# Will this change to a Trainium2 kernel pass its check?

The kernel runs 3 model parts in a row (gptneo, yuan, nllbd) on the 8 cores of one Trainium2 chip. It is written with Tile and Bass and kept as a source tree under src/, which a build step joins into one file. The check builds it, runs it in the instruction-level simulator with the race detector on, and compares the outputs with a reference. The source before the change passes.

## The change

~~~diff
--- /dev/null
+++ b/src/common/evac.py
@@ -0,0 +1,16 @@
+from src.common.names import ACT, OP
+def copy(k, engine, out, tile):
+    return engine.activation(out, tile, ACT.Copy) if engine is k.act else engine.tensor_copy(out, tile)
+def affine(k, engine, out, tile, gain, bias):
+    if engine is k.act:
+        return engine.activation(out, tile, ACT.Identity, bias=bias, scale=gain)
+    return engine.tensor_scalar(out, tile, gain, bias, op0=OP.mult, op1=OP.add)
+def plus(k, engine, out, tile, bias):
+    if engine is k.act:
+        return engine.activation(out, tile, ACT.Identity, bias=bias)
+    return engine.tensor_scalar(out, tile, bias, None, op0=OP.add)
+def relu(k, engine, out, tile, bias):
+    if engine is k.act:
+        return engine.activation(out, tile, ACT.Relu, bias=bias)
+    return engine.tensor_scalar(out, tile, bias, 0.0, op0=OP.add, op1=OP.max)
+
--- a/src/common/softmax.py
+++ b/src/common/softmax.py
@@ -1,4 +1,10 @@
-from src.common.names import ACT
-def exp(k, out, scores, shift, scale, total, sem):
-    k.act.activation(out, scores, ACT.Exp, bias=shift, scale=scale, accum_out=total).then_inc(sem, 1)
+from src.common.names import ACT, OP
+def shift(k, out, scores, sem):
+    k.dve.reduce_max(out, scores, axis=k.x_axis, negate=True).then_inc(sem, 1)
+def exp(k, out, scores, shift, total, sem):
+    k.act.activation(out, scores, ACT.Exp, bias=shift, accum_out=total).then_inc(sem, 1)
+def inverse(k, total, sem):
+    k.dve.reciprocal(total, total).then_inc(sem, 1)
+def diagonal(k, out, unit, column, sem, other=None):
+    k.dve.tensor_scalar(out, unit, column, other, op0=OP.mult, **({"op1": OP.mult} if other is not None else {})).then_inc(sem, 1)
 
--- a/src/gptneo/down.py
+++ b/src/gptneo/down.py
@@ -1,5 +1,5 @@
-from src.common import exchange
-from src.common.names import ACT, LOAD, RING
+from src.common import evac, exchange
+from src.common.names import LOAD, RING
 from src.gptneo import config
 def emit(k):
     at, sem = k.at, k.sem
@@ -15,13 +15,10 @@
             if j == 7:
                 mm.then_inc(sem["down_pe"], 1)
     for n in range(4):
+        engine, done = ((k.act, sem["down_act"]), (k.dve, sem["down_dve"]))[n % 2]
         out = at["part"][:, 2 * n : 2 * n + 2, :].rearrange("p a c -> p (a c)")
-        if n % 2 == 0:
-            k.act.wait_ge(sem["down_pe"], n + 1)
-            k.act.activation(out, k.psum["down1"][n][:, :], ACT.Copy).then_inc(sem["down_act"], 1)
-        else:
-            k.dve.wait_ge(sem["down_pe"], n + 1)
-            k.dve.tensor_copy(out, k.psum["down1"][n][:, :]).then_inc(sem["down_dve"], 1)
+        engine.wait_ge(sem["down_pe"], n + 1)
+        evac.copy(k, engine, out, k.psum["down1"][n][:, :]).then_inc(done, 1)
     k.pool.wait_ge(sem["down_act"], 2)
     k.pool.wait_ge(sem["down_dve"], 2)
     exchange.scatter(k, at["parts"][:, :, :], at["part"][:, :, :], "got_parts")
--- a/src/gptneo/norm.py
+++ b/src/gptneo/norm.py
@@ -1,5 +1,5 @@
-from src.common import consts, norms
-from src.common.names import ACT, LOAD, OP
+from src.common import consts, evac, norms
+from src.common.names import LOAD
 from src.gptneo import config
 def emit(k):
     at, sem = k.at, k.sem
@@ -20,17 +20,11 @@
             k.bf16("turn1", t // 4)[:, t % 4 * 128 : t % 4 * 128 + 128], at["h"][:, t * 128 : t * 128 + 128], at["ident"][:, :]
         ).then_inc(sem["n1_pe"], 1)
     for q in range(4):
-        if q % 2 == 0:
-            k.act.wait_ge(sem["n1_dve"], 12)
-            k.act.wait_ge(sem["n1_pe"], 5 + 4 * q)
-        else:
-            k.dve.wait_ge(sem["n1_dve"], 12)
-            k.dve.wait_ge(sem["n1_pe"], 5 + 4 * q)
+        engine, done = ((k.act, sem["n1_act"]), (k.dve, sem["n1_dve"]))[q % 2]
+        engine.wait_ge(sem["n1_dve"], 12)
+        engine.wait_ge(sem["n1_pe"], 5 + 4 * q)
         for t in range(4 * q, 4 * q + 4):
-            out, tile = at["ht"][:, t, :], k.bf16("turn1", q)[:, t % 4 * 128 : t % 4 * 128 + 128]
+            tile = k.bf16("turn1", q)[:, t % 4 * 128 : t % 4 * 128 + 128]
             gain, bias = at["gb"][:, t : t + 1], at["gb"][:, 16 + t : 17 + t]
-            if q % 2 == 0:
-                k.act.activation(out, tile, ACT.Identity, bias=bias, scale=gain).then_inc(sem["n1_act"], 1)
-            else:
-                k.dve.tensor_scalar(out, tile, gain, bias, op0=OP.mult, op1=OP.add).then_inc(sem["n1_dve"], 1)
+            evac.affine(k, engine, at["ht"][:, t, :], tile, gain, bias).then_inc(done, 1)
 
--- a/src/nllbd/attend.py
+++ b/src/nllbd/attend.py
@@ -1,5 +1,4 @@
-from src.common import exchange, pe, softmax
-from src.common.names import ACT, OP
+from src.common import evac, exchange, pe, softmax
 def emit(k, u, qt, kt, values, bias, mixt, mixes, arrived):
     at, sem, keys = k.at, k.sem, kt.shape[1]
     d, a, p0, d0, a0 = sem["at_dve"], sem["at_act"], 6 * u, 8 * u, 3 * u
@@ -14,24 +13,24 @@
     for h in range(2):
         shift, tot, scores = at["shift3"][:, h : h + 1], at["tot3"][:, h : h + 1], banks[h][:, 0:keys]
         k.dve.wait_ge(sem["at_pe"], p0 + h + 1)
-        k.dve.reduce_max(shift, scores, axis=k.x_axis, negate=True).then_inc(d, 1)
+        softmax.shift(k, shift, scores, d)
         k.act.wait_ge(d, d0 + h + 1)
-        softmax.exp(k, at["p3"][:, h, 0:keys], scores, shift, 1.0, tot, a)
+        softmax.exp(k, at["p3"][:, h, 0:keys], scores, shift, tot, a)
     for h in range(2):
         tot = at["tot3"][:, h : h + 1]
         k.dve.wait_ge(a, a0 + h + 1)
-        k.dve.reciprocal(tot, tot).then_inc(d, 1)
+        softmax.inverse(k, tot, d)
         k.dve.wait_ge(d, d0 + 2 * h + 3)
-        k.dve.tensor_scalar(at["inv3"][:, h, :], at["ident"][:, :], tot, None, op0=OP.mult).then_inc(d, 1)
+        softmax.diagonal(k, at["inv3"][:, h, :], at["ident"][:, :], tot, d)
         k.pe.wait_ge(d, d0 + 2 * h + 4)
         for j in range(keys // 128):
             tile = k.psum["weights"][h][:, j * 128 : j * 128 + 128]
             mm = k.pe.matmul(tile, at["p3"][:, h, j * 128 : j * 128 + 128], at["inv3"][:, h, :])
         mm.then_inc(sem["at_pe"], 1)
     k.act.wait_ge(sem["at_pe"], p0 + 3)
-    k.act.activation(at["pt3"][:, 0, 0:keys], k.psum["weights"][0][:, 0:keys], ACT.Copy).then_inc(a, 1)
+    evac.copy(k, k.act, at["pt3"][:, 0, 0:keys], k.psum["weights"][0][:, 0:keys]).then_inc(a, 1)
     k.dve.wait_ge(sem["at_pe"], p0 + 4)
-    k.dve.tensor_copy(at["pt3"][:, 1, 0:keys], k.psum["weights"][1][:, 0:keys]).then_inc(d, 1)
+    evac.copy(k, k.dve, at["pt3"][:, 1, 0:keys], k.psum["weights"][1][:, 0:keys]).then_inc(d, 1)
     for h in range(2):
         if h == 0:
             k.pe.wait_ge(a, a0 + 3)
@@ -40,7 +39,7 @@
         pairs = [(v[:, 64 * h : 64 * h + 64], at["pt3"][:, h, j * 128 : j * 128 + 128]) for j, v in enumerate(values)]
         pe.chain(k, k.psum["mix3"][0][64 * h : 64 * h + 64, 0:128], pairs, tile_position=(0, 64 * h)).then_inc(sem["at_pe"], 1)
     k.dve.wait_ge(sem["at_pe"], p0 + 6)
-    k.dve.tensor_scalar(mixt, k.psum["mix3"][0][:, 0:128], bias, None, op0=OP.add).then_inc(d, 1)
+    evac.plus(k, k.dve, mixt, k.psum["mix3"][0][:, 0:128], bias).then_inc(d, 1)
     k.pool.wait_ge(d, d0 + 8)
     exchange.gather_rows(k, mixes, mixt, arrived)
 
--- a/src/nllbd/memory.py
+++ b/src/nllbd/memory.py
@@ -1,5 +1,5 @@
-from src.common import pe
-from src.common.names import ACT, LOAD, RING
+from src.common import evac, pe
+from src.common.names import LOAD, RING
 from src.nllbd import config, vectors
 def turn(k):
     at, sem = k.at, k.sem
@@ -11,19 +11,16 @@
         pe.transposes(k, k.bf16("mem", a % 2), [at["mem"][:, a, t::8] for t in range(8)]).then_inc(sem["mem_pe"], 1)
         out = at["memt"][:, :, a * 128 : a * 128 + 128]
         tile = k.bf16("mem", a % 2).rearrange("p (t n) -> p t n", t=8)
-        if a % 2:
-            k.dve.wait_ge(sem["mem_pe"], a + 1)
-            k.dve.tensor_copy(out, tile).then_inc(sem["mem_dve"], 1)
-        else:
-            k.act.wait_ge(sem["mem_pe"], a + 1)
-            k.act.activation(out, tile, ACT.Copy).then_inc(sem["mem_act"], 1)
+        engine, done = ((k.act, sem["mem_act"]), (k.dve, sem["mem_dve"]))[a % 2]
+        engine.wait_ge(sem["mem_pe"], a + 1)
+        evac.copy(k, engine, out, tile).then_inc(done, 1)
 def keys(k):
     at, sem, bank = k.at, k.sem, k.psum["mem_keys"][0][:, 0:384]
     k.pe.wait_ge(sem["mem_act"], 2)
     k.pe.wait_ge(sem["mem_dve"], 1)
     pe.chain(k, bank, [(at["w_ck"][:, t, :], at["memt"][:, t, :]) for t in range(8)]).then_inc(sem["mem_pe"], 1)
     k.act.wait_ge(sem["mem_pe"], 4)
-    k.act.activation(at["kct"][:, :], bank, ACT.Identity, bias=vectors.own(k, "b_ck")).then_inc(sem["mem_act"], 1)
+    evac.plus(k, k.act, at["kct"][:, :], bank, vectors.own(k, "b_ck")).then_inc(sem["mem_act"], 1)
 def values(k):
     at, sem, bank = k.at, k.sem, k.psum["mem_values"][0]
     for a in range(3):
@@ -31,5 +28,5 @@
         mm = pe.chain(k, bank[:, a * 128 : a * 128 + 128], pairs)
     mm.then_inc(sem["mem_pe"], 1)
     k.act.wait_ge(sem["mem_pe"], 5)
-    k.act.activation(at["vc"][:, :], bank[:, 0:384], ACT.Copy).then_inc(sem["mem_act"], 1)
+    evac.copy(k, k.act, at["vc"][:, :], bank[:, 0:384]).then_inc(sem["mem_act"], 1)
 
--- a/src/nllbd/mlp.py
+++ b/src/nllbd/mlp.py
@@ -1,5 +1,5 @@
-from src.common import exchange, pe
-from src.common.names import ACT, LOAD, OP, RING
+from src.common import evac, exchange, pe
+from src.common.names import LOAD, RING
 from src.nllbd import config, norm
 def up(k):
     at, sem = k.at, k.sem
@@ -17,12 +17,9 @@
     for j in range(4):
         out, pre = at["hidt3"][:, j * 128 : j * 128 + 128], k.psum["hid3"][j % 2][:, j // 2 * 128 : j // 2 * 128 + 128]
         b = at["up3t"][:, j : j + 1]
-        if j % 2 == 0:
-            k.act.wait_ge(sem["mlp_pe"], 3)
-            k.act.activation(out, pre, ACT.Relu, bias=b).then_inc(sem["mlp_act"], 1)
-        else:
-            k.dve.wait_ge(sem["mlp_pe"], 4)
-            k.dve.tensor_scalar(out, pre, b, 0.0, op0=OP.add, op1=OP.max).then_inc(sem["mlp_dve"], 1)
+        engine, done = ((k.act, sem["mlp_act"]), (k.dve, sem["mlp_dve"]))[j % 2]
+        engine.wait_ge(sem["mlp_pe"], 3 + j % 2)
+        evac.relu(k, engine, out, pre, b).then_inc(done, 1)
 def down(k):
     at, sem = k.at, k.sem
     for i in range(config.DOWN_LOADS, config.DOWN_LOADS + 2):
@@ -35,10 +32,9 @@
             mm = pe.chain(k, k.psum["down3"][n][:, :], [pair], start=t == 0, stop=t == 3)
         mm.then_inc(sem["mlp_pe"], 1)
     part = at["part3"][:, :, :].rearrange("p r c -> p (r c)")
-    k.act.wait_ge(sem["mlp_pe"], 5)
-    k.act.activation(part[:, 0:512], k.psum["down3"][0][:, :], ACT.Copy).then_inc(sem["mlp_act"], 1)
-    k.dve.wait_ge(sem["mlp_pe"], 6)
-    k.dve.tensor_copy(part[:, 512:1024], k.psum["down3"][1][:, :]).then_inc(sem["mlp_dve"], 1)
+    for n, (engine, done) in enumerate(((k.act, sem["mlp_act"]), (k.dve, sem["mlp_dve"]))):
+        engine.wait_ge(sem["mlp_pe"], 5 + n)
+        evac.copy(k, engine, part[:, 512 * n : 512 * n + 512], k.psum["down3"][n][:, :]).then_inc(done, 1)
     k.pool.wait_ge(sem["mlp_act"], 3)
     k.pool.wait_ge(sem["mlp_dve"], 3)
     exchange.scatter(k, at["parts3"][:, :, :], at["part3"][:, :, :], "got_parts3")
--- a/src/nllbd/norm.py
+++ b/src/nllbd/norm.py
@@ -1,5 +1,5 @@
-from src.common import exchange, norms, pe
-from src.common.names import ACT, BF16, OP
+from src.common import evac, exchange, norms, pe
+from src.common.names import BF16
 from src.nllbd import config
 CHAIN = 5
 ORDER = 0, 4, 1, 5, 2, 6, 3, 7
@@ -15,15 +15,13 @@
     for part in range(2):
         tiles = [at["h3"][:, t::8] for t in range(4 * part, 4 * part + 4)]
         pe.transposes(k, k.bf16("turn3", part), tiles).then_inc(sem["ln_pe"], 1)
-    k.act.wait_ge(sem["ln_pe"], 2 * u + 1)
-    k.dve.wait_ge(sem["ln_pe"], 2 * u + 2)
     for t in range(8):
-        out, tile = at["ht3"][:, t, :], k.bf16("turn3", t // 4)[:, t % 4 * 128 : t % 4 * 128 + 128]
-        gain, shift = at["gb3f"][:, 2 * u, t : t + 1], at["gb3f"][:, 2 * u + 1, t : t + 1]
-        if t < 4:
-            k.act.activation(out, tile, ACT.Identity, bias=shift, scale=gain).then_inc(sem["ln_act"], 1)
-        else:
-            k.dve.tensor_scalar(out, tile, gain, shift, op0=OP.mult, op1=OP.add).then_inc(sem["ln_dve"], 1)
+        engine, ready = ((k.act, sem["ln_act"]), (k.dve, sem["ln_dve"]))[t // 4]
+        if t % 4 == 0:
+            engine.wait_ge(sem["ln_pe"], 2 * u + t // 4 + 1)
+        tile = k.bf16("turn3", t // 4)[:, t % 4 * 128 : t % 4 * 128 + 128]
+        gain, bias = at["gb3f"][:, 2 * u, t : t + 1], at["gb3f"][:, 2 * u + 1, t : t + 1]
+        evac.affine(k, engine, at["ht3"][:, t, :], tile, gain, bias).then_inc(ready, 1)
 def wait_tile(k, u, t):
     k.pe.wait_ge(k.sem["ln_act" if t < 4 else "ln_dve"], 4 * u + t % 4 + 1)
 
--- a/src/nllbd/project.py
+++ b/src/nllbd/project.py
@@ -1,4 +1,5 @@
-from src.common.names import ACT, LOAD, OP, RING
+from src.common import evac
+from src.common.names import LOAD, RING
 from src.nllbd import config, norm, vectors
 def own(k):
     at, sem = k.at, k.sem
@@ -11,16 +12,13 @@
             mm = k.pe.matmul(k.psum["proj"][c][:, 0:128], lhst, rhs, start=n == 0, stop=n == 7)
             if n == 7:
                 mm.then_inc(sem["proj_pe"], 1)
+    q, kt, v = (bank[:, 0:128] for bank in k.psum["proj"])
     k.act.wait_ge(sem["proj_pe"], 1)
-    k.act.activation(
-        at["qkt"][:, 0:128], k.psum["proj"][0][:, 0:128], ACT.Identity, bias=vectors.own(k, "b_q"), scale=config.SCALE
-    ).then_inc(sem["proj_act"], 1)
+    evac.affine(k, k.act, at["qkt"][:, 0:128], q, config.SCALE, vectors.own(k, "b_q")).then_inc(sem["proj_act"], 1)
     k.dve.wait_ge(sem["proj_pe"], 2)
-    k.dve.tensor_scalar(
-        at["qkt"][:, 128:256], k.psum["proj"][1][:, 0:128], vectors.own(k, "b_k"), None, op0=OP.add
-    ).then_inc(sem["proj_dve"], 1)
+    evac.plus(k, k.dve, at["qkt"][:, 128:256], kt, vectors.own(k, "b_k")).then_inc(sem["proj_dve"], 1)
     k.act.wait_ge(sem["proj_pe"], 3)
-    k.act.activation(at["v3"][:, :], k.psum["proj"][2][:, 0:128], ACT.Copy).then_inc(sem["proj_act"], 1)
+    evac.copy(k, k.act, at["v3"][:, :], v).then_inc(sem["proj_act"], 1)
 def cross(k):
     at, sem, i = k.at, k.sem, config.ATT_LOADS + 3
     k.pe.wait_ge(sem[f"ring{i % RING}"], LOAD * (i // RING + 1))
@@ -29,7 +27,6 @@
         mm = k.pe.matmul(k.psum["proj"][0][:, 0:128], at["w_att"][:, 3, t, :], at["ht3"][:, t, :], start=n == 0, stop=n == 7)
     mm.then_inc(sem["proj_pe"], 1)
     k.act.wait_ge(sem["proj_pe"], 4)
-    k.act.activation(
-        at["qct"][:, :], k.psum["proj"][0][:, 0:128], ACT.Identity, bias=vectors.own(k, "b_cq"), scale=config.SCALE
-    ).then_inc(sem["proj_act"], 1)
+    q = k.psum["proj"][0][:, 0:128]
+    evac.affine(k, k.act, at["qct"][:, :], q, config.SCALE, vectors.own(k, "b_cq")).then_inc(sem["proj_act"], 1)
 
--- a/src/yuan/keys.py
+++ b/src/yuan/keys.py
@@ -1,5 +1,5 @@
-from src.common import pe
-from src.common.names import ACT, LOAD, RING
+from src.common import evac, pe
+from src.common.names import LOAD, RING
 from src.yuan import config
 def emit(k, n):
     at, sem, i, bank = k.at, k.sem, config.KEY_LOADS[n // 2], k.bf16("keys", n % 4)
@@ -10,10 +10,7 @@
     pe.transposes(k, bank, tiles).then_inc(sem["kt_pe"], 1)
     out = at["kt"][:, n, :].rearrange("p (c r s) -> p c r s", c=8, r=8)
     tile = bank.rearrange("p (r c s) -> p c r s", c=8, r=8)
-    if n % 2:
-        k.dve.wait_ge(sem["kt_pe"], n + 1)
-        k.dve.tensor_copy(out, tile).then_inc(sem["kt_dve"], 1)
-    else:
-        k.act.wait_ge(sem["kt_pe"], n + 1)
-        k.act.activation(out, tile, ACT.Copy).then_inc(sem["kt_act"], 1)
+    engine, done = ((k.act, sem["kt_act"]), (k.dve, sem["kt_dve"]))[n % 2]
+    engine.wait_ge(sem["kt_pe"], n + 1)
+    evac.copy(k, engine, out, tile).then_inc(done, 1)
 
--- a/src/yuan/soft.py
+++ b/src/yuan/soft.py
@@ -9,18 +9,18 @@
     k.dve.wait_ge(sem["rot_dve"], rotate.SCORE)
     for h in range(2):
         k.dve.wait_ge(sem["sc_pe"], h + 1)
-        k.dve.reduce_max(col("shift", h), scores[h], axis=k.x_axis).then_inc(d, 1)
+        softmax.shift(k, col("shift", h), scores[h], d)
     for h in range(2):
         k.dve.wait_ge(d, h + 1)
-        k.dve.tensor_scalar(col("shift", h), col("shift", h), col("s_new", h), -1.0, op0=OP.max, op1=OP.mult).then_inc(d, 1)
+        k.dve.tensor_scalar(col("shift", h), col("s_new", h), -1.0, col("shift", h), op0=OP.mult, op1=OP.min).then_inc(d, 1)
     for h in range(2):
         k.act.wait_ge(d, h + 3)
-        softmax.exp(k, at[f"p{h}"][:, :], scores[h], col("shift", h), 1.0, col("sum", h), a)
+        softmax.exp(k, at[f"p{h}"][:, :], scores[h], col("shift", h), col("sum", h), a)
         k.act.activation(col("p_new", h), col("s_new", h), ACT.Exp, bias=col("shift", h)).then_inc(a, 1)
     k.dve.wait_ge(a, 4)
     k.dve.tensor_tensor(at["tot"][:, :], at["sum"][:, :], at["p_new"][:, :], OP.add).then_inc(d, 1)
     k.dve.wait_ge(d, 5)
-    k.dve.reciprocal(at["tot"][:, :], at["tot"][:, :]).then_inc(d, 1)
+    softmax.inverse(k, at["tot"][:, :], d)
     k.dve.wait_ge(d, 6)
     for h in range(2):
         out = at["pn"][:, :].rearrange("p (r h s) -> p h r s", r=8, h=2)[:, h, :, :]
@@ -33,7 +33,5 @@
     for c in range(8):
         k.dve.tensor_scalar(at["pd"][:, c, :], at["pt"][:, :], at["own8"][:, c : c + 1], None, op0=OP.mult).then_inc(d, 1)
     for h in range(2):
-        k.dve.tensor_scalar(
-            at[f"diag{h}"][:, :], at["unperm"][:, :], col("p_new", h), col("tot", h), op0=OP.mult, op1=OP.mult
-        ).then_inc(d, 1)
+        softmax.diagonal(k, at[f"diag{h}"][:, :], at["unperm"][:, :], col("p_new", h), d, col("tot", h))
 
--- a/src/yuan/values.py
+++ b/src/yuan/values.py
@@ -1,4 +1,5 @@
-from src.common.names import ACT, LOAD, RING
+from src.common import evac
+from src.common.names import LOAD, RING
 from src.yuan import config, soft
 def emit(k):
     at, sem = k.at, k.sem
@@ -22,5 +23,5 @@
         )
     mm.then_inc(sem["pv_pe"], 1)
     k.act.wait_ge(sem["pv_pe"], 1)
-    k.act.activation(at["mixt"][:, :], k.psum["mix"][0][:, 0:256], ACT.Copy).then_inc(sem["mix_act"], 1)
+    evac.copy(k, k.act, at["mixt"][:, :], k.psum["mix"][0][:, 0:256]).then_inc(sem["mix_act"], 1)
 
~~~

## Review

Nothing has been run yet; the change moves evacuation copies into a new evac.py and reshapes softmax.py. Which files of src exist, so that each changed helper and its callers can be followed?

~~~text
$ wc -l src/*
    1 src/NAME
  206 src/build.py
   71 src/common/arena.py
   30 src/common/banks.py
   11 src/common/bias.py
   32 src/common/consts.py
    8 src/common/exchange.py
   17 src/common/kit.py
    4 src/common/names.py
   18 src/common/norms.py
   12 src/common/pe.py
   11 src/common/semaphores.py
    3 src/common/softmax.py
   11 src/common/stream.py
    5 src/common/vectors.py
   14 src/gptneo/config.py
   27 src/gptneo/down.py
   34 src/gptneo/finish.py
   26 src/gptneo/load.py
   35 src/gptneo/norm.py
    8 src/gptneo/plan.py
   33 src/gptneo/up.py
   13 src/main.py
   45 src/nllbd/attend.py
   18 src/nllbd/config.py
   14 src/nllbd/finish.py
   29 src/nllbd/load.py
   34 src/nllbd/memory.py
   27 src/nllbd/merge.py
   44 src/nllbd/mlp.py
   28 src/nllbd/norm.py
   31 src/nllbd/plan.py
   34 src/nllbd/project.py
   25 src/nllbd/vectors.py
  120 src/schedule.py
   19 src/yuan/config.py
   18 src/yuan/keys.py
   17 src/yuan/load.py
   26 src/yuan/output.py
    9 src/yuan/plan.py
   31 src/yuan/project.py
   41 src/yuan/rotate.py
   17 src/yuan/scores.py
   38 src/yuan/soft.py
   25 src/yuan/values.py
   15 src/yuan/vectors.py
 1335 total
~~~

The listing shows src/common/evac.py absent before the change. Does kit.py make k.act one stable object, as "engine is k.act" in evac.py needs?

~~~text
$ cat -n src/common/kit.py | sed -n '1,17p'
1	from concourse import mybir
2	from src.common import arena, banks, names, semaphores
3	class Kit:
4	    def __init__(self, tc, ins, outs):
5	        self.tc, self.nc, self.ins, self.outs = tc, tc.nc, ins, outs
6	        self.pe, self.act, self.dve = tc.nc.tensor, tc.nc.scalar, tc.nc.vector
7	        self.pool, self.sp = tc.nc.gpsimd, tc.nc.sync
8	        self.x_axis = mybir.AxisListType.X
9	        self.sem = {n: tc.alloc_semaphore(n, fresh=True) for n in semaphores.ALL}
10	        self.bank = [tc.nc.alloc_psum_tensor(f"bank{i}", [128, 512], names.F32) for i in range(8)]
11	        self.psum = {n: [self.bank[i] for i in numbers] for n, numbers in banks.PLAN.items()}
12	        self.core = None
13	        self.at = {n: arena.place(tc.nc, n, *spot) for n, spot in arena.spots().items()}
14	    def bf16(self, name, i=0):
15	        return self.psum[name][i][:, :].bitcast(names.BF16)
16	    def flat(self, name):
17	        return self.at[name][:, :, :].rearrange("p a c -> p (a c)")
~~~

kit.py line 6 binds k.act once, so the identity test in evac.py holds. In src/yuan/soft.py, which waits, counts and operands surround the rewritten shift lines?

~~~text
$ cat -n src/yuan/soft.py | sed -n '1,38p'
1	from src.common import softmax
2	from src.common.names import ACT, OP
3	from src.yuan import rotate
4	EXPANDED, DIAGONAL = 17, 19
5	def emit(k):
6	    at, sem, d, a = k.at, k.sem, k.sem["soft_dve"], k.sem["soft_act"]
7	    col = lambda name, h: at[name][:, h : h + 1]
8	    scores = [bank[:, 0:128] for bank in k.psum["scores"]]
9	    k.dve.wait_ge(sem["rot_dve"], rotate.SCORE)
10	    for h in range(2):
11	        k.dve.wait_ge(sem["sc_pe"], h + 1)
12	        k.dve.reduce_max(col("shift", h), scores[h], axis=k.x_axis).then_inc(d, 1)
13	    for h in range(2):
14	        k.dve.wait_ge(d, h + 1)
15	        k.dve.tensor_scalar(col("shift", h), col("shift", h), col("s_new", h), -1.0, op0=OP.max, op1=OP.mult).then_inc(d, 1)
16	    for h in range(2):
17	        k.act.wait_ge(d, h + 3)
18	        softmax.exp(k, at[f"p{h}"][:, :], scores[h], col("shift", h), 1.0, col("sum", h), a)
19	        k.act.activation(col("p_new", h), col("s_new", h), ACT.Exp, bias=col("shift", h)).then_inc(a, 1)
20	    k.dve.wait_ge(a, 4)
21	    k.dve.tensor_tensor(at["tot"][:, :], at["sum"][:, :], at["p_new"][:, :], OP.add).then_inc(d, 1)
22	    k.dve.wait_ge(d, 5)
23	    k.dve.reciprocal(at["tot"][:, :], at["tot"][:, :]).then_inc(d, 1)
24	    k.dve.wait_ge(d, 6)
25	    for h in range(2):
26	        out = at["pn"][:, :].rearrange("p (r h s) -> p h r s", r=8, h=2)[:, h, :, :]
27	        k.dve.tensor_scalar(
28	            out, at[f"p{h}"][:, :].rearrange("p (r s) -> p r s", r=8), col("tot", h), None, op0=OP.mult
29	        ).then_inc(d, 1)
30	    k.dve.wait_ge(d, 8)
31	    k.dve.transpose(at["pt"][:, :], at["pn"][:, :]).then_inc(d, 1)
32	    k.dve.wait_ge(d, 9)
33	    for c in range(8):
34	        k.dve.tensor_scalar(at["pd"][:, c, :], at["pt"][:, :], at["own8"][:, c : c + 1], None, op0=OP.mult).then_inc(d, 1)
35	    for h in range(2):
36	        k.dve.tensor_scalar(
37	            at[f"diag{h}"][:, :], at["unperm"][:, :], col("p_new", h), col("tot", h), op0=OP.mult, op1=OP.mult
38	        ).then_inc(d, 1)
~~~

soft.py lines 12 to 15 keep counts d 1 to 4. Open hazards: proj bank count in the new unpacking, operand form of the min instruction, negate, exp scale default, s_new order. How many banks does proj hold in banks.py?

~~~text
$ cat -n src/common/banks.py | sed -n '1,30p'
1	PLAN = {
2	    "gain1": (4,),
3	    "turn1": (0, 1, 2, 3),
4	    "hid1": (4, 5),
5	    "down1": (0, 1, 2, 3),
6	    "turns": (2,),
7	    "columns": (3,),
8	    "y0": (0,),
9	    "y0t": (1,),
10	    "keys": (4, 5, 6, 7),
11	    "qkv": (3, 0, 1),
12	    "qt": (2,),
13	    "scores": (0, 1),
14	    "mix": (2,),
15	    "y1": (3,),
16	    "turn3": (6, 7),
17	    "proj": (0, 1, 2),
18	    "scores_own": (3, 0),
19	    "weights": (6, 7),
20	    "mix3": (1,),
21	    "mem": (6, 7),
22	    "merge": (4,),
23	    "mem_keys": (2,),
24	    "mem_values": (0,),
25	    "scores_mem": (3, 2),
26	    "hid3": (0, 1),
27	    "down3": (2, 3),
28	    "y2": (6,),
29	    "awake": (5,),
30	}
~~~

banks.py line 17 gives proj three banks, so the unpacking fits. Does src/schedule.py depend on the text or function names of the emitted lines, so that moved waits or a new helper file could change what it accepts?

~~~text
$ cat -n src/schedule.py | sed -n '1,80p'
1	from src.common import bias, consts, exchange, pe, stream
2	from src.common.names import ACT, BF16
3	from src.gptneo import down, finish, load, norm, up
4	from src.nllbd import attend, memory, merge, mlp, plan, project as nllbd_project
5	from src.nllbd import config as nllbd
6	from src.nllbd import finish as nllbd_finish
7	from src.nllbd import load as nllbd_load
8	from src.nllbd import norm as nllbd_norm
9	from src.nllbd import vectors as nllbd_vectors
10	from src.yuan import keys, output, project, rotate, scores, soft, values, vectors
11	from src.yuan import config as yuan
12	from src.yuan import load as yuan_load
13	def gptneo_layer(k):
14	    stream.batch(k, "rows", load.rows(k), k.act)
15	    stream.batch(k, "small", load.small(k), k.act)
16	    keys_values = yuan_load.keys(k) + yuan_load.values(k)
17	    stream.feed(k, 0, load.up(k) + load.down(k))
18	    stream.feed(k, yuan.KEY_LOADS[0], keys_values[:4], ahead=2)
19	    w_qk = [(*pair, None) for c in range(2) for pair in yuan_load.projection(k, c)]
20	    stream.feed(k, yuan.W_LOADS, w_qk, ahead=3)
21	    stream.feed(k, yuan.KEY_LOADS[4], keys_values[4:])
22	    stream.feed(k, nllbd.ATT_LOADS, [load for i in range(3) for load in nllbd_load.projection(k, i)])
23	    consts.make(k)
24	    k.act.wait_ge(k.sem["boot"], consts.BOOT)
25	    consts.table(k, ACT.Gelu_apprx_tanh)
26	    norm.emit(k)
27	    stream.batch(k, "cos", yuan_load.small(k), k.pool)
28	    stream.batch(k, "small3", nllbd_load.small(k), k.pool)
29	    load.own_columns(k)
30	    consts.later(k)
31	    up.emit(k)
32	    consts.table(k, ACT.Exp)
33	    down.emit(k)
34	    stream.batch(k, "w_v", yuan_load.projection(k, 2), k.act)
35	    vectors.emit(k)
36	    nllbd_vectors.emit(k)
37	    for n in range(4):
38	        keys.emit(k, n)
39	    finish.emit(k)
40	    for n in range(4, yuan.EARLY):
41	        keys.emit(k, n)
42	def yuan_layer(k):
43	    project.emit(k)
44	    rotate.emit(k)
45	    bias.make(k)
46	    consts.causal(k, nllbd.NEG)
47	    stream.batch(k, "w_o", yuan_load.w_o(k), k.pool)
48	    exchange.gather(k, k.at["y0_all"][:, :, :], k.at["y0"][:, :], "got_y0")
49	    for n in range(yuan.EARLY, 34):
50	        if n < 32:
51	            keys.emit(k, n)
52	        for m in range(min(2 * (n - yuan.EARLY), n - 2), min(2 * (n - yuan.EARLY) + 2, n - 1)):
53	            scores.emit(k, m)
54	    soft.emit(k)
55	    values.emit(k)
56	    output.emit(k)
57	def attention(k):
58	    at, sem = k.at, k.sem
59	    stream.feed(k, nllbd.ATT_LOADS + 3, nllbd_load.attention(k) + nllbd_load.mlp(k))
60	    nllbd_load.own_columns(k)
61	    k.pe.wait_ge(sem["causal"], 2)
62	    nllbd_norm.emit(k, 0, at["y1_all"], "got_y1")
63	    nllbd_project.own(k)
64	    k.pe.wait_ge(sem["proj_act"], 2)
65	    k.pe.wait_ge(sem["proj_dve"], 1)
66	    attend.emit(
67	        k, 0, at["qkt"][:, 0:128], at["qkt"][:, 128:256], [at["v3"]], nllbd_vectors.own(k, "b_v"),
68	        at["mixt3"][:, :], at["mixes3"][:, :, :], "got_mix3",
69	    )
70	    memory.turn(k)
71	    pe.warm(k, 2)
72	    merge.emit(k, 0, at["mixes3"], "got_mix3")
73	    memory.keys(k)
74	    pe.warm(k, 2)
75	    k.pe.wait_ge(sem["got_x2"], exchange.ALL)
76	    memory.values(k)
77	    nllbd_norm.emit(k, 1, at["all_x2"], "got_x2")
78	    nllbd_project.cross(k)
79	    k.pe.wait_ge(sem["proj_act"], 3)
80	    k.pe.wait_ge(sem["mem_act"], 4)
~~~

schedule.py, as far as printed, calls functions by name, passes tiles and itself waits on semaphores; no printed line reads the text of the emitted lines. In rotate.py, which lines write s_new and tag rot_dve, and does SCORE cover the write that the rewritten min instruction reads?

~~~text
$ cat -n src/yuan/rotate.py | sed -n '1,41p'
1	from src.common.names import OP
2	SPREAD, SCORE = 9, 13
3	def products(k, bank, rs, t1, t2):
4	    at, d = k.at, k.sem["rot_dve"]
5	    x = bank[:, 0:256].rearrange("p (h t e) -> p h t e", h=2, t=2)
6	    cos = at["cos"][:, :].unsqueeze(1).broadcast_to([128, 2, 128])
7	    sin = at["sin"][:, :].unsqueeze(1).broadcast_to([128, 2, 64])
8	    k.dve.scalar_tensor_tensor(t1, bank[:, 0:256].rearrange("p (h e) -> p h e", h=2), rs, cos, OP.mult, OP.mult).then_inc(d, 1)
9	    k.dve.scalar_tensor_tensor(t2[:, :, 0, :], x[:, :, 1, :], rs, sin, OP.mult, OP.mult).then_inc(d, 1)
10	    k.dve.scalar_tensor_tensor(t2[:, :, 1, :], x[:, :, 0, :], rs, sin, OP.mult, OP.mult).then_inc(d, 1)
11	def halves(k, out, t1, t2):
12	    d = k.sem["rot_dve"]
13	    k.dve.tensor_tensor(out[:, :, 0, :], t1[:, :, 0, :], t2[:, :, 0, :], OP.subtract).then_inc(d, 1)
14	    k.dve.tensor_tensor(out[:, :, 1, :], t1[:, :, 1, :], t2[:, :, 1, :], OP.add).then_inc(d, 1)
15	def emit(k):
16	    at, sem, d = k.at, k.sem, k.sem["rot_dve"]
17	    split = lambda name: at[name][:, :].rearrange("p (h t e) -> p h t e", h=2, t=2)
18	    k.dve.wait_ge(sem["vec_dve"], 3)
19	    k.dve.wait_ge(sem["rms"], 4)
20	    k.dve.wait_ge(sem["qkv_pe"], 1)
21	    products(k, k.psum["qkv"][0], at["rsq"][:, 0:1], at["turn1"][:, :].rearrange("p (h e) -> p h e", h=2), split("turn2"))
22	    k.dve.wait_ge(d, 3)
23	    halves(k, split("q16"), split("turn1"), split("turn2"))
24	    k.pe.wait_ge(d, 5)
25	    for h in range(2):
26	        k.pe.transpose(
27	            k.bf16("qt")[:, h * 128 : h * 128 + 128], at["q16"][:, h * 128 : h * 128 + 128], at["ident"][:, :]
28	        ).then_inc(sem["qt_pe"], 1)
29	    k.dve.wait_ge(sem["qkv_pe"], 2)
30	    products(k, k.psum["qkv"][1], at["rs"][:, 0:1], at["turn3"][:, :].rearrange("p (h e) -> p h e", h=2), split("turn4"))
31	    k.dve.wait_ge(sem["qt_pe"], 2)
32	    k.dve.wait_ge(sem["spread"], 1)
33	    k.dve.tensor_copy(at["spread"][:, :, 0::33], k.bf16("qt")[:, 0:256].rearrange("p (w m) -> p w m", m=32)).then_inc(d, 1)
34	    k.dve.wait_ge(d, 8)
35	    halves(k, split("turn1"), split("turn3"), split("turn4"))
36	    k.dve.wait_ge(d, 11)
37	    k.dve.tensor_tensor(at["turn2"][:, :], at["q16"][:, :], at["turn1"][:, :], OP.mult).then_inc(d, 1)
38	    k.dve.wait_ge(d, 12)
39	    k.dve.tensor_reduce(
40	        at["s_new"][:, :], at["turn2"][:, :].rearrange("p (h e) -> p h e", h=2), axis=k.x_axis, op=OP.add
41	    ).then_inc(d, 1)
~~~

The five increments of rotate.py 8 to 14, twice, with those of lines 33, 37 and 41 make SCORE 13 after line 41. Does negate apply the sign to the reduced result or to the inputs, which decides the new shift in soft.py? In attend.py, which locals, waits and counts stand beside the replaced calls?

~~~text
$ cat -n src/nllbd/attend.py | sed -n '1,45p'
1	from src.common import exchange, pe, softmax
2	from src.common.names import ACT, OP
3	def emit(k, u, qt, kt, values, bias, mixt, mixes, arrived):
4	    at, sem, keys = k.at, k.sem, kt.shape[1]
5	    d, a, p0, d0, a0 = sem["at_dve"], sem["at_act"], 6 * u, 8 * u, 3 * u
6	    banks = k.psum["scores_mem" if u else "scores_own"]
7	    for h in range(2):
8	        rows, out = slice(64 * h, 64 * h + 64), banks[h][:, 0:keys]
9	        mm = pe.chain(k, out, [(qt[rows, :], kt[rows, :])], stop=u == 1, tile_position=(64 * h, 0))
10	        if u == 0:
11	            mm = pe.chain(k, out, [(at["ident"][:, :], at["causal"][:, :])], start=False)
12	        mm.then_inc(sem["at_pe"], 1)
13	    pe.warm(k, 3 + u)
14	    for h in range(2):
15	        shift, tot, scores = at["shift3"][:, h : h + 1], at["tot3"][:, h : h + 1], banks[h][:, 0:keys]
16	        k.dve.wait_ge(sem["at_pe"], p0 + h + 1)
17	        k.dve.reduce_max(shift, scores, axis=k.x_axis, negate=True).then_inc(d, 1)
18	        k.act.wait_ge(d, d0 + h + 1)
19	        softmax.exp(k, at["p3"][:, h, 0:keys], scores, shift, 1.0, tot, a)
20	    for h in range(2):
21	        tot = at["tot3"][:, h : h + 1]
22	        k.dve.wait_ge(a, a0 + h + 1)
23	        k.dve.reciprocal(tot, tot).then_inc(d, 1)
24	        k.dve.wait_ge(d, d0 + 2 * h + 3)
25	        k.dve.tensor_scalar(at["inv3"][:, h, :], at["ident"][:, :], tot, None, op0=OP.mult).then_inc(d, 1)
26	        k.pe.wait_ge(d, d0 + 2 * h + 4)
27	        for j in range(keys // 128):
28	            tile = k.psum["weights"][h][:, j * 128 : j * 128 + 128]
29	            mm = k.pe.matmul(tile, at["p3"][:, h, j * 128 : j * 128 + 128], at["inv3"][:, h, :])
30	        mm.then_inc(sem["at_pe"], 1)
31	    k.act.wait_ge(sem["at_pe"], p0 + 3)
32	    k.act.activation(at["pt3"][:, 0, 0:keys], k.psum["weights"][0][:, 0:keys], ACT.Copy).then_inc(a, 1)
33	    k.dve.wait_ge(sem["at_pe"], p0 + 4)
34	    k.dve.tensor_copy(at["pt3"][:, 1, 0:keys], k.psum["weights"][1][:, 0:keys]).then_inc(d, 1)
35	    for h in range(2):
36	        if h == 0:
37	            k.pe.wait_ge(a, a0 + 3)
38	        else:
39	            k.pe.wait_ge(d, d0 + 7)
40	        pairs = [(v[:, 64 * h : 64 * h + 64], at["pt3"][:, h, j * 128 : j * 128 + 128]) for j, v in enumerate(values)]
41	        pe.chain(k, k.psum["mix3"][0][64 * h : 64 * h + 64, 0:128], pairs, tile_position=(0, 64 * h)).then_inc(sem["at_pe"], 1)
42	    k.dve.wait_ge(sem["at_pe"], p0 + 6)
43	    k.dve.tensor_scalar(mixt, k.psum["mix3"][0][:, 0:128], bias, None, op0=OP.add).then_inc(d, 1)
44	    k.pool.wait_ge(d, d0 + 8)
45	    exchange.gather_rows(k, mixes, mixt, arrived)
~~~

attend.py line 17 uses negate already. In mlp.py, do the indices and wait counts of the old branches equal those of the new loops, including the one that replaces lines 38 to 41?

~~~text
$ cat -n src/nllbd/mlp.py | sed -n '1,44p'
1	from src.common import exchange, pe
2	from src.common.names import ACT, LOAD, OP, RING
3	from src.nllbd import config, norm
4	def up(k):
5	    at, sem = k.at, k.sem
6	    for i in range(config.UP_LOADS, config.UP_LOADS + 2):
7	        k.pe.wait_ge(sem[f"ring{i % RING}"], LOAD * (i // RING + 1))
8	    for n, t in enumerate(norm.ORDER):
9	        norm.wait_tile(k, 2, t)
10	        for j in range(4):
11	            mm = k.pe.matmul(
12	                k.psum["hid3"][j % 2][:, j // 2 * 128 : j // 2 * 128 + 128], at["w_up3"][:, t, j * 128 : j * 128 + 128],
13	                at["ht3"][:, t, :], start=n == 0 and j < 2, stop=n == 7 and j >= 2, skip_group_check=True,
14	            )
15	            if n == 7:
16	                mm.then_inc(sem["mlp_pe"], 1)
17	    for j in range(4):
18	        out, pre = at["hidt3"][:, j * 128 : j * 128 + 128], k.psum["hid3"][j % 2][:, j // 2 * 128 : j // 2 * 128 + 128]
19	        b = at["up3t"][:, j : j + 1]
20	        if j % 2 == 0:
21	            k.act.wait_ge(sem["mlp_pe"], 3)
22	            k.act.activation(out, pre, ACT.Relu, bias=b).then_inc(sem["mlp_act"], 1)
23	        else:
24	            k.dve.wait_ge(sem["mlp_pe"], 4)
25	            k.dve.tensor_scalar(out, pre, b, 0.0, op0=OP.add, op1=OP.max).then_inc(sem["mlp_dve"], 1)
26	def down(k):
27	    at, sem = k.at, k.sem
28	    for i in range(config.DOWN_LOADS, config.DOWN_LOADS + 2):
29	        k.pe.wait_ge(sem[f"ring{i % RING}"], LOAD * (i // RING + 1))
30	    for n in range(2):
31	        for t in range(4):
32	            if n == 0:
33	                k.pe.wait_ge(sem["mlp_dve" if t % 2 else "mlp_act"], t // 2 + 1)
34	            pair = (at["hidt3"][:, t * 128 : t * 128 + 128], at["w_down3"][:, t, 512 * n : 512 * n + 512])
35	            mm = pe.chain(k, k.psum["down3"][n][:, :], [pair], start=t == 0, stop=t == 3)
36	        mm.then_inc(sem["mlp_pe"], 1)
37	    part = at["part3"][:, :, :].rearrange("p r c -> p (r c)")
38	    k.act.wait_ge(sem["mlp_pe"], 5)
39	    k.act.activation(part[:, 0:512], k.psum["down3"][0][:, :], ACT.Copy).then_inc(sem["mlp_act"], 1)
40	    k.dve.wait_ge(sem["mlp_pe"], 6)
41	    k.dve.tensor_copy(part[:, 512:1024], k.psum["down3"][1][:, :]).then_inc(sem["mlp_dve"], 1)
42	    k.pool.wait_ge(sem["mlp_act"], 3)
43	    k.pool.wait_ge(sem["mlp_dve"], 3)
44	    exchange.scatter(k, at["parts3"][:, :, :], at["part3"][:, :, :], "got_parts3")
~~~

mlp.py keeps banks and counts. In nllbd/norm.py the wait of the DVE engine moves behind four ACT instructions: which waits and instructions stand around it?

~~~text
$ cat -n src/nllbd/norm.py | sed -n '1,28p'
1	from src.common import exchange, norms, pe
2	from src.common.names import ACT, BF16, OP
3	from src.nllbd import config
4	CHAIN = 5
5	ORDER = 0, 4, 1, 5, 2, 6, 3, 7
6	def emit(k, u, rows, arrived):
7	    at, sem, done = k.at, k.sem, CHAIN * u
8	    k.dve.wait_ge(sem[arrived], exchange.ALL)
9	    k.dve.bn_aggr(at["mv3"][:, :], rows[:, 0:8, 64:70]).then_inc(sem["ln"], 1)
10	    norms.rstd(k, at["rstd3"][:, :], at["mv3"][:, 1:2], config.EPS, sem["ln"], done + 1)
11	    pieces = [rows[:, 4 * n : 4 * n + 4, 0:64].bitcast(BF16) for n in range(2)]
12	    norms.centre(k, at["h3"], pieces, at["mv3"], at["rstd3"][:, 0:1], sem["ln"], done + 3)
13	    pe.warm(k, (5, 0, 5)[u])
14	    k.pe.wait_ge(sem["ln"], done + 5)
15	    for part in range(2):
16	        tiles = [at["h3"][:, t::8] for t in range(4 * part, 4 * part + 4)]
17	        pe.transposes(k, k.bf16("turn3", part), tiles).then_inc(sem["ln_pe"], 1)
18	    k.act.wait_ge(sem["ln_pe"], 2 * u + 1)
19	    k.dve.wait_ge(sem["ln_pe"], 2 * u + 2)
20	    for t in range(8):
21	        out, tile = at["ht3"][:, t, :], k.bf16("turn3", t // 4)[:, t % 4 * 128 : t % 4 * 128 + 128]
22	        gain, shift = at["gb3f"][:, 2 * u, t : t + 1], at["gb3f"][:, 2 * u + 1, t : t + 1]
23	        if t < 4:
24	            k.act.activation(out, tile, ACT.Identity, bias=shift, scale=gain).then_inc(sem["ln_act"], 1)
25	        else:
26	            k.dve.tensor_scalar(out, tile, gain, shift, op0=OP.mult, op1=OP.add).then_inc(sem["ln_dve"], 1)
27	def wait_tile(k, u, t):
28	    k.pe.wait_ge(k.sem["ln_act" if t < 4 else "ln_dve"], 4 * u + t % 4 + 1)
~~~

nllbd/norm.py keeps banks and counts. Is OP the library's AluOpType, and what is NEG?

~~~text
$ grep -rnE 'AluOpType|NEG\b|OP\.min|SCALE|OP\.max' src
src/nllbd/config.py:4:EPS, SCALE, NEG = 1e-05, 0.125, -1e30
src/nllbd/mlp.py:25:            k.dve.tensor_scalar(out, pre, b, 0.0, op0=OP.add, op1=OP.max).then_inc(sem["mlp_dve"], 1)
src/nllbd/project.py:16:        at["qkt"][:, 0:128], k.psum["proj"][0][:, 0:128], ACT.Identity, bias=vectors.own(k, "b_q"), scale=config.SCALE
src/nllbd/project.py:33:        at["qct"][:, :], k.psum["proj"][0][:, 0:128], ACT.Identity, bias=vectors.own(k, "b_cq"), scale=config.SCALE
src/nllbd/vectors.py:22:        k.dve.tensor_scalar(col, col, config.SCALE, None, op0=OP.mult).then_inc(sem["vec_dve"], 1)
src/schedule.py:46:    consts.causal(k, nllbd.NEG)
src/common/names.py:3:OP, ACT = mybir.AluOpType, mybir.ActivationFunctionType
src/yuan/soft.py:15:        k.dve.tensor_scalar(col("shift", h), col("shift", h), col("s_new", h), -1.0, op0=OP.max, op1=OP.mult).then_inc(d, 1)
src/yuan/config.py:4:EPS, SCALE = 1e-06, 0.088388348
src/yuan/project.py:15:    k.dve.tensor_scalar(at["rsq"][:, :], at["rs"][:, :], config.SCALE, None, op0=OP.mult).then_inc(sem["rms"], 1)
~~~

names.py line 3 binds OP to AluOpType. In arena.py, where do shift, s_new, sum, tot and p_new lie, and can another live tile share bytes with shift while the reordered write and read of soft.py happen?

~~~text
$ cat -n src/common/arena.py | sed -n '1,71p'
1	from math import prod
2	from src.common.names import BF16, F32
3	BASE, END = 16512, 229344
4	A = BASE
5	B = A + 65536
6	D = B + 65536
7	E = D + 24576
8	LANES = (
9	    (A, 65536, (("w_up", [128, 16, 1024], BF16), ("w_down", [128, 8, 2048], BF16))),
10	    (B + 40960, 24576, (
11	        ("x", [128, 2048], BF16), ("h", [128, 2048], BF16), ("ht", [128, 16, 128], BF16),
12	        ("hidt", [128, 8, 128], BF16), ("part", [128, 8, 256], BF16), ("parts", [128, 8, 256], BF16),
13	        ("b_up", [1, 1024], BF16),
14	    )),
15	    (B + 40960, 512, (("y0sq", [128, 256], BF16),)),
16	    (A, 65536, (("kv", [128, 32, 1024], BF16),)),
17	    (B, 65536, (("kt", [128, 32, 1024], BF16),)),
18	    (B, 2048, (("gb3", [6, 1024], BF16),)),
19	    (D, 24576, (("w_qkv", [128, 3, 8, 512], BF16),)),
20	    (B + 32768, 1024, (("gb_rows", [32, 128], BF16), ("x_own", [128, 256], BF16))),
21	    (D, 24576, (("pick", [8, 8, 128], BF16), ("causal", [128, 128], BF16))),
22	    (B, 65536, (
23	        ("w_att", [128, 4, 8, 128], BF16), ("w_o3", [128, 8, 128], BF16), ("w_co3", [128, 8, 128], BF16), ("w_up3", [128, 8, 512], BF16),
24	        ("w_down3", [128, 4, 1024], BF16),
25	    )),
26	    (A, 65536, (
27	        ("mem", [128, 3, 1024], BF16), ("memt", [128, 8, 384], BF16), ("w_ck", [128, 8, 128], BF16), ("w_cv", [128, 8, 128], BF16),
28	        ("h3", [128, 1024], BF16), ("ht3", [128, 8, 128], BF16), ("mv3", [128, 2], F32),
29	        ("rstd3", [128, 1], F32), ("qkt", [128, 256], BF16), ("qct", [128, 128], BF16), ("v3", [128, 128], BF16),
30	        ("p3", [128, 2, 384], BF16), ("inv3", [128, 2, 128], BF16), ("pt3", [128, 2, 384], BF16), ("shift3", [128, 2], F32),
31	        ("tot3", [128, 2], F32), ("mixt3", [128, 128], BF16), ("mixtc", [128, 128], BF16), ("own_x2", [128, 128], F32), ("msg_x2", [128, 70], F32), ("msg_x3", [128, 70], F32),
32	        ("own_x3", [128, 128], F32), ("x_own3", [128, 64], F32), ("hidt3", [128, 512], BF16), ("part3", [128, 8, 128], BF16),
33	        ("y2", [128, 128], BF16),
34	    )),
35	    (E, 8192, (*((f"turn{i}", [128, 256], F32) for i in (1, 2, 3, 4)),)),
36	    (E, 8192, (
37	        ("p0", [128, 128], F32), ("p1", [128, 128], F32), ("pn", [128, 256], BF16), ("pt", [128, 256], BF16),
38	        ("pd", [128, 8, 256], BF16),
39	    )),
40	    (E, 8192, (("y1_all", [128, 16, 70], F32),)),
41	    (E + 8192, 16384, (("spread", [128, 8, 1024], BF16),)),
42	    (E + 8192, 16384, (
43	        ("mixes3", [128, 8, 128], BF16), ("mixesc", [128, 8, 128], BF16), ("parts3", [128, 8, 128], BF16),
44	        ("all_x2", [128, 8, 70], F32), ("all_x3", [128, 8, 70], F32), ("y2_all", [128, 8, 128], BF16),
45	    )),
46	    (E + 24576, END - E - 24576, (
47	        ("ident", [128, 128], BF16), ("perm", [128, 128], BF16), ("unperm", [128, 128], BF16), ("ones", [1, 128], BF16), ("mhalf", [128, 1], F32), ("spare", [128, 1], F32),
48	        ("gb", [128, 32], F32), ("b_down", [1, 256], BF16),
49	        ("g_next", [1, 256], BF16), ("turns", [1, 192], BF16), ("g_next32", [128, 2], F32), ("stats", [128, 4, 6], F32), ("mv", [128, 2], F32),
50	        ("rstd", [128, 1], F32), ("y0", [128, 256], BF16),
51	        ("msg0", [128, 129], F32), ("msgs0", [128, 8, 129], F32), ("y0_all", [128, 8, 256], BF16),
52	        ("w_o", [128, 16, 256], BF16), ("cos", [128, 128], F32), ("sin", [128, 64], F32),
53	        ("ms", [128, 1], F32), ("rs", [128, 1], F32), ("q16", [128, 256], BF16), ("v16", [128, 256], BF16),
54	        ("s_new", [128, 2], F32), ("p_new", [128, 2], F32), ("shift", [128, 2], F32), ("sum", [128, 2], F32), ("tot", [128, 2], F32),
55	        ("own8", [128, 8], F32), ("rsq", [128, 1], F32), ("diag0", [128, 128], BF16), ("diag1", [128, 128], BF16),
56	        ("mixt", [128, 256], BF16), ("mixes", [128, 8, 256], BF16), ("y1", [128, 2, 70], F32),
57	        ("gb3f", [128, 6, 8], F32), ("own3t", [128, 6], F32), ("up3t", [128, 4], F32),
58	        ("kct", [128, 384], BF16), ("vc", [128, 384], BF16), ("own3", [6, 128], BF16), ("cols3", [3, 128], BF16), ("up3", [4, 128], BF16),
59	    )),
60	)
61	def spots():
62	    out = {}
63	    for base, room, tensors in LANES:
64	        at = base
65	        for name, shape, dtype in tensors:
66	            out[name] = (at, shape, dtype)
67	            at += -(-prod(shape[1:]) * (4 if dtype == F32 else 2) // 32) * 32
68	        assert at <= base + room, (tensors[0][0], at - base, room)
69	    return out
70	def place(nc, name, offset, shape, dtype):
71	    return nc.alloc_sbuf_tensor_at(name, shape, dtype, offset=offset)
~~~

shift has its own slot in the last lane of arena.py. Unread: gptneo/down.py, gptneo/norm.py, nllbd/memory.py, nllbd/project.py, yuan/keys.py and yuan/values.py beyond the printed change, and the lowering of mixed scalar slots. Does the changed kernel pass?

## Verdict

1. The change moves copies into evac.py and softmax helpers; only soft.py lines 12 and 15 compute differently.
2. Engine choice: kit.py line 6 binds k.act once, so "engine is k.act" holds. Removed lines and new tuples agree in waits, banks and semaphores (mlp.py 17 to 41). In nllbd/norm.py the DVE wait only moves behind ACT instructions and still precedes DVE's first read of turn3.
3. Unpacking: banks.py line 17 gives proj three banks.
4. Lost wait: s_new is increment 13 of rot_dve (3+2+3+1+2+1+1, rotate.py 21 to 41), and soft.py line 9 waits for SCORE, 13. Line 14 still separates the reduction from the reader of shift; sc_pe waits stay. soft_dve counts stay: 2+2+1+1+2+1+8=17, EXPANDED, then 19, DIAGONAL.
5. Memory: arena.py is untouched; shift and s_new have separate slots on line 54.
6. Weightiest risk, values: min(-s_new, -max) equals -max(s_new, max). Negation likely applies to the result: attend.py line 17 passes with NEG -1e30 masks, where negated inputs would give huge shifts. Scale's default is likely 1.0, as soft.py line 19 omits it.
7. Open: lowering of a number before a pointer. shift and s_new are both F32; acceptance is likely. In-place scalar reads are likely safe.

Forecast: passes.

## The check

~~~text
tile_stack_gptneo_yuan_nllbd.py: 45 modules, 1170 lines
Relative error of output 0 in the simulator: 2.730e-03
Relative error of output 1 in the simulator: 3.980e-03
Relative error of output 2 in the simulator: 6.624e-03
1 passed
~~~

## What the pass rests on

The changed kernel passed: three outputs with errors up to 6.624e-03, so the mixed slots were accepted. In the changed soft.py, does the wait between softmax.shift and the min instruction stand on one line that occurs once, and what else on DVE lies between them?

~~~text
$ cat -n src/yuan/soft.py | sed -n '1,37p'
1	from src.common import softmax
2	from src.common.names import ACT, OP
3	from src.yuan import rotate
4	EXPANDED, DIAGONAL = 17, 19
5	def emit(k):
6	    at, sem, d, a = k.at, k.sem, k.sem["soft_dve"], k.sem["soft_act"]
7	    col = lambda name, h: at[name][:, h : h + 1]
8	    scores = [bank[:, 0:128] for bank in k.psum["scores"]]
9	    k.dve.wait_ge(sem["rot_dve"], rotate.SCORE)
10	    for h in range(2):
11	        k.dve.wait_ge(sem["sc_pe"], h + 1)
12	        softmax.shift(k, col("shift", h), scores[h], d)
13	    for h in range(2):
14	        k.dve.wait_ge(d, h + 1)
15	        k.dve.tensor_scalar(col("shift", h), col("s_new", h), -1.0, col("shift", h), op0=OP.mult, op1=OP.min).then_inc(d, 1)
16	    for h in range(2):
17	        k.act.wait_ge(d, h + 3)
18	        softmax.exp(k, at[f"p{h}"][:, :], scores[h], col("shift", h), col("sum", h), a)
19	        k.act.activation(col("p_new", h), col("s_new", h), ACT.Exp, bias=col("shift", h)).then_inc(a, 1)
20	    k.dve.wait_ge(a, 4)
21	    k.dve.tensor_tensor(at["tot"][:, :], at["sum"][:, :], at["p_new"][:, :], OP.add).then_inc(d, 1)
22	    k.dve.wait_ge(d, 5)
23	    softmax.inverse(k, at["tot"][:, :], d)
24	    k.dve.wait_ge(d, 6)
25	    for h in range(2):
26	        out = at["pn"][:, :].rearrange("p (r h s) -> p h r s", r=8, h=2)[:, h, :, :]
27	        k.dve.tensor_scalar(
28	            out, at[f"p{h}"][:, :].rearrange("p (r s) -> p r s", r=8), col("tot", h), None, op0=OP.mult
29	        ).then_inc(d, 1)
30	    k.dve.wait_ge(d, 8)
31	    k.dve.transpose(at["pt"][:, :], at["pn"][:, :]).then_inc(d, 1)
32	    k.dve.wait_ge(d, 9)
33	    for c in range(8):
34	        k.dve.tensor_scalar(at["pd"][:, c, :], at["pt"][:, :], at["own8"][:, c : c + 1], None, op0=OP.mult).then_inc(d, 1)
35	    for h in range(2):
36	        softmax.diagonal(k, at[f"diag{h}"][:, :], at["unperm"][:, :], col("p_new", h), d, col("tot", h))
~~~

In the changed soft.py the wait stands on line 14, once, between softmax.shift and the min instruction; for head 0 the reduction of head 1 also lies between them. What does 02-vector-engine.md say near line 325 of a column that one DVE instruction writes and the next reads as its scalar, with no semaphore?

~~~text
$ cat -n docs/trainium-docs/engines/02-vector-engine.md | sed -n '318,332p'
(library or docs, not printed)
~~~

Where do the docs say whether the race detector takes two instructions of one engine as ordered without a semaphore?

~~~text
$ grep -rnE '[Rr]ace detect|RaceCondition|same[- ]engine' docs
(library or docs, not printed)
~~~

Does the check report a race on shift once line 14 is gone?

soft.py line 14 makes the DVE queue wait until softmax.shift has completed for head h before line 15 reads shift as a scalar pointer and writes it in place. The change moved that read from the tensor operand to the second scalar slot. Line 9 covers the write of s_new, and the sc_pe waits cover that of the scores; neither covers the reduction's write of shift. Without line 14 no semaphore orders the reduction's write of shift with the min instruction on the same engine, so the race detector should likely report a read of shift that is not ordered with its write.

~~~diff
--- a/src/yuan/soft.py
+++ b/src/yuan/soft.py
@@ -11,7 +11,6 @@
         k.dve.wait_ge(sem["sc_pe"], h + 1)
         softmax.shift(k, col("shift", h), scores[h], d)
     for h in range(2):
-        k.dve.wait_ge(d, h + 1)
         k.dve.tensor_scalar(col("shift", h), col("s_new", h), -1.0, col("shift", h), op0=OP.mult, op1=OP.min).then_inc(d, 1)
     for h in range(2):
         k.act.wait_ge(d, h + 3)
~~~

The build likely succeeds and the run stops with a data race, RaceCondition, between the reduction of src/common/softmax.py and the tensor_scalar of src/yuan/soft.py on the tensor shift, both on the DVE engine.

~~~text
tile_stack_gptneo_yuan_nllbd.py: 45 modules, 1169 lines
E   concourse.bass_interp.WorkerRaceCondition: Worker process crashed during simulation: 1 (exit code 1), 2 (exit code 1), 3 (exit code 1), 4 (exit code 1), 5 (exit code 1), 6 (exit code 1), 7 (exit code 1), 8 (exit code 1)
E   Worker 1 raised bass_rust.RaceCondition: Single-core race (core 0)
E   READ(timed_kernel/shift_187) without proper synchronization with prior op WRITE(timed_kernel/shift_187) which is DVE instruction #67, but this READ is only synchronized with DVE instructions through #66.
E   Prior Instruction I-1508 : DVE TensorReduce wait:S[sc_pe]>=1 out=[dt.float32@timed_kernel/shift_187_set:[[2, 128], [1, 1]]] in=[dt.float32@bank0_set:[[512, 128], [1, 128]]] op=AluOpType.max axis=AxisListType.X negate=True  update:S[soft_dve]++1 layer=timed_kernel
E   Current Instruction I-1511 : DVE TensorScalarPtr out=[dt.float32@timed_kernel/shift_187_set:[[2, 128], [1, 1]]] in=[dt.float32@timed_kernel/s_new_185_set:[[2, 128], [1, 1]], -1, dt.float32@timed_kernel/shift_187_set:[[2, 128], [1, 1]]] op0=AluOpType.mult reverse0=False op1=AluOpType.min reverse1=False apply_transpose=False is_tensor_scalar_addr=False is_scalar_tensor_tensor=False is_tensor_tensor_scan=False negate_second_output=False  update:S[soft_dve]++1 layer=timed_kernel
E   Prior WRITE AP: PhysicalAccessPattern(ap=[[2, 128], [1, 1]], offset=0, dtype=dt.float32, dynamic_ap_info=None, memref='timed_kernel/shift_187', memsetref='timed_kernel/shift_187_set', shape_register=None, bass_ap=None)
E   Current READ AP: PhysicalAccessPattern(ap=[[2, 128], [1, 1]], offset=0, dtype=dt.float32, dynamic_ap_info=None, memref='timed_kernel/shift_187', memsetref='timed_kernel/shift_187_set', shape_register=None, bass_ap=None)
E   Shadow view of prior WRITE:1226
E   Shadow view of current READ:1226
E   Prior Instruction Traceback:
E     File "test_sim_stack_gptneo_yuan_nllbd.py", line 1161, in test_tile_stack_gptneo_yuan_nllbd
E       _rtest()
E     File "test_sim_stack_gptneo_yuan_nllbd.py", line 867, in test_tile_stack_gptneo_yuan_nllbd
E       _ret = tile_stack_gptneo_yuan_nllbd_kernel(tc, ins, outs)
E     File "src/main.py:13, in tile_stack_gptneo_yuan_nllbd_kernel
E       schedule__run(k)
E     File "src/schedule.py:107, in schedule__run
E       schedule__yuan_layer(k)
E     File "src/schedule.py:54, in schedule__yuan_layer
E       yuan_soft__emit(k)
E     File "src/yuan/soft.py:12, in yuan_soft__emit
E       common_softmax__shift(k, col("shift", h), scores[h], d)
E     File "src/common/softmax.py:3, in common_softmax__shift
E       k.dve.reduce_max(out, scores, axis=k.x_axis, negate=True).then_inc(sem, 1)
E   Current Instruction Traceback:
E     File "test_sim_stack_gptneo_yuan_nllbd.py", line 1161, in test_tile_stack_gptneo_yuan_nllbd
E       _rtest()
E     File "test_sim_stack_gptneo_yuan_nllbd.py", line 867, in test_tile_stack_gptneo_yuan_nllbd
E       _ret = tile_stack_gptneo_yuan_nllbd_kernel(tc, ins, outs)
E     File "src/main.py:13, in tile_stack_gptneo_yuan_nllbd_kernel
E       schedule__run(k)
E     File "src/schedule.py:107, in schedule__run
E       schedule__yuan_layer(k)
E     File "src/schedule.py:54, in schedule__yuan_layer
E       yuan_soft__emit(k)
E     File "src/yuan/soft.py:14, in yuan_soft__emit
E       k.dve.tensor_scalar(col("shift", h), col("s_new", h), -1.0, col("shift", h), op0=common_names__OP.mult, op1=common_names__OP.min).then_inc(d, 1)
E   caused by RuntimeError: in instruction I-1511: OpDebugInfo(OpDebugInfoData { op_name: None, tensorizer_id: None, filename: Some("tile_stack_gptneo_yuan_nllbd.py"), lineno: Some(952), bass_funcname: Some("yuan_soft__emit"), kernel_name: Some("test_tile_stack_gptneo_yuan_nllbd:timed_kernel"), 
E   (The other workers' errors are in this exception's `raised`, and on stderr.)
1 failed
~~~

## Why

In src/yuan/soft.py the DVE reduction, now in softmax.shift, writes the negated maximum into shift, and tensor_scalar takes the minimum of that and -s_new, which equals the old -max(shift, s_new). The change moved shift from the tensor operand to the second scalar slot but kept the soft_dve wait for h + 1 before that read, and it passed. With that wait alone removed, worker 1 raised RaceCondition: the tensor_scalar read of shift was not synchronized with the TensorReduce write, DVE instruction #67. The runs do not isolate the wait on rot_dve, the arithmetic or the helpers in evac.py. The source before and the changed kernel, both with a soft_dve wait between the DVE write and DVE read of shift, passed; the version without it failed, though both instructions sit on one engine.

Read before the verdict: src/common/kit.py:1-17, src/yuan/soft.py:1-38, src/common/banks.py:1-30, src/schedule.py:1-80, src/yuan/rotate.py:1-41, src/nllbd/attend.py:1-45, src/nllbd/mlp.py:1-44, src/nllbd/norm.py:1-28, src/common/arena.py:1-71.
